# Will this change to a Trainium2 kernel pass its check?

The kernel runs 3 model parts in a row (falcon3, mt5d, qwen306) on the 8 cores of one Trainium2 chip. It is written with Tile and Bass and kept as a source tree under src/, which a build step joins into one file. The check builds it, runs it in the instruction-level simulator with the race detector on, and compares the outputs with a reference. The source before the change passes.

## The change

~~~diff
--- a/src/schedule.py
+++ b/src/schedule.py
@@ -102,9 +102,7 @@
     down.send(k, 1)
     memory.tail(k)
     with Section(k):
-        q_load.keys(k, 0, 8)
-        q_load.front(k)
-        q_load.values(k, 0, 1)
+        q_load.keys(k, 0, 5)
         cross.first(k)
     with Section(k):
         cross.second(k)
@@ -118,7 +116,8 @@
         reduce.add_up(k, 1, 4, k.A)
     with Section(k):
         k.w.hold_for(p.h_all)
-        q_load.values(k, 1, 5)
+        q_load.keys(k, 5, 8)
+        q_load.front(k)
         m_ffn.run(k)
     m_ffn.send(k)
 def qwen306(k):
@@ -135,7 +134,7 @@
     reduce.send(k)
     with Section(k):
         k.w.hold_sent(k.m.next)
-        q_load.values(k, 5, 8)
+        q_load.values(k, 0, 8)
         q_load.rest(k)
         q_qkv.take_x(k, 4)
         warm(k, 7, 4)
~~~

## Review

The diff moves q_load.keys, q_load.front and q_load.values between sections of src/schedule.py around lines 102 to 138. Which sections, holds and sends surround the moved calls, and what runs between the old and new places of each load?

~~~text
$ cat -n src/schedule.py | sed -n '80,159p'
80	        down.product(k, (13,))
81	        factor = p.norm.factors(k.bank[5], p.small[0:32, 15:16])
82	        down.product(k, (14, 15))
83	        k.section.uses("VA", p.small)
84	    with Section(k):
85	        qkv.keys_values(k, factor)
86	    qkv.send(k)
87	    with Section(k):
88	        qkv.query(k, "wq", 4, factor)
89	        memory.turn(k)
90	        warm(k, 1, 2)
91	        memory.project(k)
92	    memory.send(k)
93	    with Section(k):
94	        m_attention.first(k)
95	    with Section(k):
96	        m_attention.second(k)
97	        out.add_to_x(k, "wo", 7)
98	        p.norm.begin(p.x[:], "mt5d_g_c", p.x_in, p.h)
99	        warm(k, 2, 3)
100	        qkv.query(k, "wcq", 1, sums=0)
101	        k.G.wait(p.q_in)
102	    down.send(k, 1)
103	    memory.tail(k)
104	    with Section(k):
105	        q_load.keys(k, 0, 8)
106	        q_load.front(k)
107	        q_load.values(k, 0, 1)
108	        cross.first(k)
109	    with Section(k):
110	        cross.second(k)
111	        out.add_to_x(k, "wco", 1)
112	        p.norm.begin(p.x[:], "mt5d_g_m", p.x_in)
113	        p.norm.scaled(k.bank[2], p.hn[:], (3, 3))
114	        k.section.uses("V", p.hn)
115	    k.x.gather(p.h_all[:], p.hn[:].rearrange("p i n -> p (i n)"), "R p f -> S p R f")
116	    with Section(k):
117	        tables(k, GELU)
118	        reduce.add_up(k, 1, 4, k.A)
119	    with Section(k):
120	        k.w.hold_for(p.h_all)
121	        q_load.values(k, 1, 5)
122	        m_ffn.run(k)
123	    m_ffn.send(k)
124	def qwen306(k):
125	    p = k.q
126	    with Section(k):
127	        tables(k, LN_EXP)
128	        k.pool.memset(p.qrow[:], 0.0)
129	        k.pool.memset(p.sum2[:], 0.0)
130	        p.zeroed = k.G.up(k.pool.memset(p.qpad[:], 0.0))
131	        warm(k, 5, 2)
132	        k.turner.run(k, 16, (0, 1, 2, 3, 7))
133	        reduce.rows(k, (4, 6))
134	        k.section.uses("G", p.qpad, p.qrow, p.sum2)
135	    reduce.send(k)
136	    with Section(k):
137	        k.w.hold_sent(k.m.next)
138	        q_load.values(k, 5, 8)
139	        q_load.rest(k)
140	        q_qkv.take_x(k, 4)
141	        warm(k, 7, 4)
142	        q_qkv.turn(k, *q_qkv.project(k, 5))
143	        warm(k, 7, 5)
144	        full, s2 = q_attention.scores(k)
145	        done = q_attention.rows(k, full, s2)
146	        warm(k, 5, 7)
147	        q_attention.mixed(k, done)
148	        q_ffn.parts(k, p.wo, p.mix, 2, 2, p.part[0], p.mix_in, p.w_in["wo"])
149	    q_ffn.send(k, p.sum1, p.part[0])
150	    k.is_first = k.sp.partition_id() == 0
151	    reduce.store(k)
152	    with Section(k):
153	        m_reduce.run(k, (3, 4))
154	        warm(k, 7, 4)
155	    m_reduce.send(k)
156	    with Section(k):
157	        p.x_in = q_ffn.total(k, p.sum1, 5, p.x)
158	        p.norm.begin(p.x[:], "qwen306_g_m", p.x_in, p.h)
159	        warm(k, 7, 3)
~~~

The printed lines show the loads in three sections: the cross.first section, the one with hold_for(p.h_all) before m_ffn.run, and the qwen306 one with hold_sent(k.m.next). Following the name q_load from the diff: where are keys, values, front and rest defined and called?

~~~text
$ grep -rnE 'q_load|def (keys|values|front|rest|hold_for|hold_sent)\b|keys_in|values_in|\bkc\b|\bvc\b' src
src/schedule.py:9:from src.qwen306 import attention as q_attention, cache, config as q_config, ffn as q_ffn, load as q_load, plan as q_plan, qkv as q_qkv
src/schedule.py:105:        q_load.keys(k, 0, 8)
src/schedule.py:106:        q_load.front(k)
src/schedule.py:107:        q_load.values(k, 0, 1)
src/schedule.py:121:        q_load.values(k, 1, 5)
src/schedule.py:138:        q_load.values(k, 5, 8)
src/schedule.py:139:        q_load.rest(k)
src/qwen306/load.py:14:def keys(k, lo, hi):
src/qwen306/load.py:16:def front(k):
src/qwen306/load.py:19:def values(k, lo, hi):
src/qwen306/load.py:21:def rest(k):
src/common/stream.py:19:    def hold_sent(self, tensor):
src/common/stream.py:23:    def hold_for(self, *tensors):
src/mt5d/memory.py:42:def keys(k, h, lo, hi):
src/mt5d/memory.py:46:def values(k, h, tile):
~~~

The grep puts keys, front, values and rest in src/qwen306/load.py at lines 14 to 21, and hold_sent and hold_for in src/common/stream.py at lines 19 and 23. Which tiles do the four loads fill, and through which queue?

~~~text
$ cat -n src/qwen306/load.py | sed -n '1,50p'
1	def paired(k, name, source):
2	    dst = getattr(k.q, name)
3	    src = k.ins["qwen306_" + source].rearrange("(c p m) n -> p c (m n)", p=128, m=2)
4	    k.q.w_in[name] = [k.w.load(dst, dst[:].rearrange("p (c m) n -> p c (m n)", m=2), src)]
5	def plain(k, name, source):
6	    dst = getattr(k.q, name)
7	    k.q.w_in[name] = [k.w.load(dst, dst[:], k.ins["qwen306_" + source].rearrange("(k p) n -> p k n", p=128))]
8	def past(k, name, source, lo, hi):
9	    dst = getattr(k.q, name)
10	    src = k.ins[source].rearrange("b o (p t) d -> p (b o) (t d)", p=128)
11	    for h in range(lo, hi):
12	        mark = k.w.load(dst, dst[:, 2 * h:2 * h + 2].rearrange("p b t d -> p b (t d)"), src[:, 2 * h:2 * h + 2, :])
13	        k.q.w_in.setdefault(name, []).append(mark)
14	def keys(k, lo, hi):
15	    past(k, "k_rows", "qwen306_k_past", lo, hi)
16	def front(k):
17	    for n in ("wq", "wk", "wv"):
18	        paired(k, n, "w_" + n[1:])
19	def values(k, lo, hi):
20	    past(k, "v_past", "qwen306_v_past", lo, hi)
21	def rest(k):
22	    plain(k, "wo", "w_o")
23	    paired(k, "gate", "w_gate")
24	    paired(k, "up", "w_up")
25	    plain(k, "down", "w_down")
~~~

The same grep puts hold_sent at line 19 and hold_for at line 23 of src/common/stream.py. What does a hold make the loading queue wait for, and to which later loads does it apply?

~~~text
$ cat -n src/common/stream.py | sed -n '1,60p'
1	from src.common.lines import Counter
2	DEPTH = 6
3	class Stream:
4	    def __init__(self, k):
5	        self.k, self.line = k, k.S
6	        self.slots = [Counter(k, f"w{i}") for i in range(DEPTH)]
7	        self.depth, self.marks = 4, []
8	    def load(self, tensor, dst, src):
9	        slot = self.slots[len(self.marks) % DEPTH]
10	        self.line.wait((slot, slot.n))
11	        if len(self.marks) >= self.depth:
12	            self.line.wait(self.marks[-self.depth])
13	        mark = slot.up(self.line.eng.dma_start(out=dst, in_=src), 16)
14	        self.marks.append(mark)
15	        self.k.section.finish(mark, tensor)
16	        return mark
17	    def hold(self, *marks):
18	        self.line.wait(*marks)
19	    def hold_sent(self, tensor):
20	        sp = self.line.eng
21	        sp.clobber_nop([sp.lower_ap(tensor[:])])
22	        self.k.section.uses("P", tensor)
23	    def hold_for(self, *tensors):
24	        sp = self.line.eng
25	        sp.keepalive_nop([sp.lower_ap(t[:]) for t in tensors])
26	        self.k.section.uses("P", *tensors)
27	class Batch:
28	    def __init__(self, k, name, engine):
29	        self.k, self.count, self.tensors, self.engine = k, Counter(k, name), {}, engine
30	    def load(self, tensor, dst, src):
31	        self.count.up(self.engine.dma_start(out=dst, in_=src), 16)
32	        self.tensors[id(tensor)] = tensor
33	    def close(self):
34	        mark = (self.count, self.count.n)
35	        self.k.section.finish(mark, *self.tensors.values())
36	        return mark
~~~

load.py lines 8 to 20 fill k_rows, v_past, wq, wk and wv; stream.py lines 8 to 16 wait for the slot's earlier load and the load four back. Hazards: shared bytes, mark index or count, and S-queue blocking. Where are these tiles placed and read?

~~~text
$ grep -rnE 'k_rows|v_past|w_in\b|h_all|\bm\.next|k\.q\b.*=|qpad|"wq"' src
src/schedule.py:88:        qkv.query(k, "wq", 4, factor)
src/schedule.py:115:    k.x.gather(p.h_all[:], p.hn[:].rearrange("p i n -> p (i n)"), "R p f -> S p R f")
src/schedule.py:120:        k.w.hold_for(p.h_all)
src/schedule.py:130:        p.zeroed = k.G.up(k.pool.memset(p.qpad[:], 0.0))
src/schedule.py:134:        k.section.uses("G", p.qpad, p.qrow, p.sum2)
src/schedule.py:137:        k.w.hold_sent(k.m.next)
src/schedule.py:148:        q_ffn.parts(k, p.wo, p.mix, 2, 2, p.part[0], p.mix_in, p.w_in["wo"])
src/schedule.py:161:        q_ffn.parts(k, p.down, p.hid, 3, 2, p.part[1], hid, p.w_in["down"])
src/schedule.py:172:    k.f, k.m, k.q = plan.Plan(k.arena), m_plan.Plan(k.arena), q_plan.Plan(k.arena)
src/schedule.py:177:    into = (*f.mix_all, *f.x1_all, f.ssq_all, f.x1_own, *f.part_in, m.k_all, *m.v_all, m.ck_all, m.cv_all, m.h_all, m.part_in, m.next_in, q.sum1, q.sum2)
src/qwen306/plan.py:5:        self.w_in = {}
src/qwen306/plan.py:7:        self.v_past = B.take("q_v_past", [128, 16, 4, 128], BF16, (F_FFN2 + 1, Q_ATT))
src/qwen306/plan.py:8:        self.k_rows = B.take("q_k_rows", [128, 16, 4, 128], BF16, (F_FFN2 + 1, Q_QKV))
src/qwen306/plan.py:24:        self.qpad = E.take("q_qpad", [128, 16, 32], BF16, live)
src/qwen306/attention.py:12:            mm = k.pe.matmul(b[32 * j:32 * j + 32, :], p.qpad[:, 4 * j + i, :], p.kT[:, 4 * j + i, :], start=i == 0, stop=i == 3)
src/qwen306/attention.py:16:    k.section.uses("P", p.qrow, p.k, p.qpad, p.kT)
src/qwen306/attention.py:45:        k.P.wait(p.w_in["v_past"][i // 2])
src/qwen306/attention.py:47:            mm = k.pe.matmul(o[:, 2 * i:2 * i + 2], p.v_past[:, i, t, :], p.pT[:, t, 2 * i:2 * i + 2], start=False, stop=t == 3, skip_group_check=True)
src/qwen306/attention.py:50:    k.section.uses("P", p.p, p.pT, p.v, p.v_past, p.mix, c.ident)
src/qwen306/ffn.py:25:    k.P.wait(p.norm.ready, *p.w_in["gate"], *p.w_in["up"])
src/qwen306/cache.py:11:            k.P.wait(free.get(bank), p.w_in["k_rows"][b // 2])
src/qwen306/cache.py:13:                full = k.pe.transpose(ps[:, 128 * t:128 * t + 128], p.k_rows[:, b, t, :], k.c.ident[:])
src/qwen306/cache.py:17:        k.section.uses("P", p.k_rows, k.c.ident)
src/qwen306/load.py:4:    k.q.w_in[name] = [k.w.load(dst, dst[:].rearrange("p (c m) n -> p c (m n)", m=2), src)]
src/qwen306/load.py:7:    k.q.w_in[name] = [k.w.load(dst, dst[:], k.ins["qwen306_" + source].rearrange("(k p) n -> p k n", p=128))]
src/qwen306/load.py:13:        k.q.w_in.setdefault(name, []).append(mark)
src/qwen306/load.py:15:    past(k, "k_rows", "qwen306_k_past", lo, hi)
src/qwen306/load.py:17:    for n in ("wq", "wk", "wv"):
src/qwen306/load.py:20:    past(k, "v_past", "qwen306_v_past", lo, hi)
src/qwen306/qkv.py:7:    k.V.wait(added(k, b, lambda s: k.m.next_in[:, s, :], 96))
src/qwen306/qkv.py:14:    k.section.uses("P", k.m.next_in, k.c.ident)
src/qwen306/qkv.py:27:    k.P.wait(p.norm.ready, *p.w_in["wq"], *p.w_in["wk"], *p.w_in["wv"])
src/qwen306/qkv.py:66:        pad = k.dve.tensor_copy(p.qpad[:, i::4, 2 * i:2 * i + 2], p.q[:, i::4, :])
src/qwen306/qkv.py:68:    k.section.uses("P", p.usq, p.v, p.qpad, p.qrow, c.turn, c.ones_f)
src/common/shards.py:17:        "qwen306_k_past": (None, ALL, None, None), "qwen306_v_past": (None, ALL, None, None),
src/mt5d/plan.py:5:        self.w_in = {}
src/mt5d/plan.py:20:        for n, last in (("wq", M_QKV), ("wk", M_QKV), ("wv", M_QKV), ("wo", M_MID), ("wcq", M_MID)):
src/mt5d/plan.py:29:        self.h_all = B.take("m_h_all", [128, 8, 144], BF16, (M_CO, M_FFN))
src/mt5d/memory.py:6:    k.P.wait(*p.w_in["mem"])
src/mt5d/memory.py:17:    k.P.wait(*p.memT_in, *p.w_in["wck"], *p.w_in["wcv"])
(54 lines in all)
~~~

The grep shows k_rows read in cache.py line 13 after a k.P.wait call with its mark in line 11, v_past in attention.py line 47 after line 45, and both placed in qwen306/plan.py lines 7 and 8. What does cache.py transpose per call, and for how many blocks?

~~~text
$ cat -n src/qwen306/cache.py | sed -n '1,30p'
1	from src.common.arena import BF16
2	class Turner:
3	    def __init__(self, k):
4	        self.next = 0
5	    def run(self, k, count, banks):
6	        p, free = k.q, {}
7	        for i in range(count):
8	            b, bank = self.next, banks[i % len(banks)]
9	            self.next += 1
10	            ps = k.bank[bank].bitcast(BF16)
11	            k.P.wait(free.get(bank), p.w_in["k_rows"][b // 2])
12	            for t in range(4):
13	                full = k.pe.transpose(ps[:, 128 * t:128 * t + 128], p.k_rows[:, b, t, :], k.c.ident[:])
14	            line, copy = (k.A, k.act.copy) if b % 5 in (1, 3) else (k.V, k.dve.tensor_copy)
15	            line.wait(k.P.up(full))
16	            free[bank] = line.up(copy(p.kT[:, b, :], ps[:, 0:512]))
17	        k.section.uses("P", p.k_rows, k.c.ident)
18	        k.section.uses("VA", p.kT, *(k.bank[i] for i in banks))
19	        return list(free.values())
~~~

cache.py line 11 passes k_rows mark b // 2 to k.P.wait before each block, so a mark must exist when run is traced. qwen306/plan.py lines 7 and 8 give the lifetimes. Where do wq, wk, wv and the other qwen306 tiles lie, and from which section to which?

~~~text
$ cat -n src/qwen306/plan.py | sed -n '1,50p'
1	from src.common.arena import BF16, F32
2	from src.common.stages import F_FFN2, M_CO, M_SELF, Q_ATT, Q_FFN, Q_OUT, Q_QKV
3	class Plan:
4	    def __init__(self, a):
5	        self.w_in = {}
6	        B = a.region("B1")
7	        self.v_past = B.take("q_v_past", [128, 16, 4, 128], BF16, (F_FFN2 + 1, Q_ATT))
8	        self.k_rows = B.take("q_k_rows", [128, 16, 4, 128], BF16, (F_FFN2 + 1, Q_QKV))
9	        self.kT = a.region("C", 16).take("q_kT", [128, 16, 512], BF16, (M_SELF, Q_ATT))
10	        D = a.region("D")
11	        self.gate = D.take("q_gate", [128, 8, 384], BF16, (M_SELF, Q_FFN))
12	        self.up = D.take("q_up", [128, 8, 384], BF16, (M_SELF, Q_FFN))
13	        self.sum1 = a.region("X").take("q_sum1", [128, 8, 128], BF16, (M_CO, Q_OUT))
14	        self.sum2 = a.region("B0", 29.5).take("q_sum2", [128, 8, 128], BF16, (M_CO, Q_OUT))
15	        A = a.region("A")
16	        late = (M_SELF, Q_OUT)
17	        self.wq = A.take("q_wq", [128, 8, 256], BF16, late)
18	        self.wk = A.take("q_wk", [128, 8, 128], BF16, late)
19	        self.wv = A.take("q_wv", [128, 8, 128], BF16, late)
20	        self.wo = A.take("q_wo", [128, 2, 1024], BF16, late)
21	        self.down = A.take("q_down", [128, 3, 1024], BF16, late)
22	        E = a.region("E", 0, 8)
23	        live = (M_CO, Q_OUT)
24	        self.qpad = E.take("q_qpad", [128, 16, 32], BF16, live)
25	        self.qrow = E.take("q_qrow", [128, 4, 32], BF16, live)
26	        self.x = E.take("q_x", [128, 8, 16], F32, live)
27	        self.x0 = E.take("q_x0", [128, 8, 16], BF16, live)
28	        self.h = E.take("q_h", [128, 8, 16], BF16, live)
29	        self.hg = E.take("q_hg", [128, 8, 16], F32, live)
30	        self.sq = E.take("q_sq", [128, 8, 16], BF16, live)
31	        self.r = E.take("q_r", [128, 16], F32, live)
32	        self.col = E.take("q_col", [16, 1], F32, live)
33	        self.u, self.usq, self.ur, self.t = (E.take("q_" + n, [128, 48], F32, live) for n in ("u", "usq", "ur", "t"))
34	        self.q = E.take("q_q", [128, 16, 2], BF16, live)
35	        self.k = E.take("q_k", [128, 16], BF16, live)
36	        self.v = E.take("q_v", [16, 128], BF16, live)
37	        self.s2 = E.take("q_s2", [128, 16], F32, live)
38	        self.small = E.take("q_small", [128, 8], F32, live)
39	        self.p = E.take("q_p", [128, 528], BF16, live)
40	        self.pT = E.take("q_pT", [128, 5, 32], BF16, live)
41	        self.mix = E.take("q_mix", [128, 2, 16], BF16, live)
42	        self.part = [E.take(f"q_part{i}", [128, 128], BF16, live) for i in range(2)]
43	        self.g = E.take("q_g", [128, 2, 48], F32, live)
44	        self.act = E.take("q_act", [128, 48], F32, live)
45	        self.hid = E.take("q_hid", [128, 3, 16], BF16, live)
46	        S = a.region("S", 8, 5)
47	        self.y2T = S.take("q_y2T", [128, 8, 16], BF16, (Q_FFN, Q_OUT))
48	        self.y2r = S.take("q_y2r", [16, 1024], BF16, (Q_FFN, Q_OUT))
~~~

q_kT, the tile that run fills, is live from M_SELF in plan.py line 9, before the qwen306 sections, and moved loads only start later within lifetimes beginning at M_SELF or F_FFN2 + 1. Is k.turner run anywhere besides schedule.py line 132, and with what counts?

~~~text
$ grep -rnE 'turner|Turner|\bkeepalive|clobber_nop|k\.w\.(load|depth|hold)|\.depth' src
src/schedule.py:42:                k.w.hold_sent(p.mix[1])
src/schedule.py:53:        k.w.hold_for(p.x1_all[0])
src/schedule.py:58:        k.w.depth = 6
src/schedule.py:72:        k.w.depth = 4
src/schedule.py:73:        k.w.hold(k.f.tile_in[9])
src/schedule.py:120:        k.w.hold_for(p.h_all)
src/schedule.py:132:        k.turner.run(k, 16, (0, 1, 2, 3, 7))
src/schedule.py:137:        k.w.hold_sent(k.m.next)
src/schedule.py:176:    k.turner = cache.Turner(k)
src/qwen306/cache.py:2:class Turner:
src/qwen306/load.py:4:    k.q.w_in[name] = [k.w.load(dst, dst[:].rearrange("p (c m) n -> p c (m n)", m=2), src)]
src/qwen306/load.py:7:    k.q.w_in[name] = [k.w.load(dst, dst[:], k.ins["qwen306_" + source].rearrange("(k p) n -> p k n", p=128))]
src/qwen306/load.py:12:        mark = k.w.load(dst, dst[:, 2 * h:2 * h + 2].rearrange("p b t d -> p b (t d)"), src[:, 2 * h:2 * h + 2, :])
src/common/stream.py:7:        self.depth, self.marks = 4, []
src/common/stream.py:11:        if len(self.marks) >= self.depth:
src/common/stream.py:12:            self.line.wait(self.marks[-self.depth])
src/common/stream.py:21:        sp.clobber_nop([sp.lower_ap(tensor[:])])
src/common/stream.py:25:        sp.keepalive_nop([sp.lower_ap(t[:]) for t in tensors])
src/mt5d/load.py:5:    k.m.w_in[name] = [k.w.load(dst, dst[:, n * i:n * i + n], src[:, n * i:n * i + n]) for i in range(pieces)]
src/mt5d/load.py:10:    k.m.w_in[name] = [k.w.load(dst, rows[:, n * i:n * i + n], src[:, n * i:n * i + n]) for i in range(pieces)]
src/mt5d/load.py:13:    p.w_in["mem"] = [k.w.load(p.mem, p.mem[:, 0, :], ins["mt5d_mem"][0:128, :]),
src/mt5d/load.py:14:                     k.w.load(p.mem, p.mem[0:32, 1, :], ins["mt5d_mem"][128:160, :])]
src/falcon3/load.py:4:    p.x_in = [k.w.load(p.x_rows, p.x_rows[:, t, :], src[:, t, :]) for t in range(2)]
src/falcon3/load.py:17:                p.w_in[n].append(k.w.load(w, w[:, 8 * h:8 * h + 8, :], src[:, 8 * h:8 * h + 8, :]))
src/falcon3/load.py:31:        k.w.load(w, *paired(k, w[:, 8 * h:8 * h + 8, :], "falcon3_w_o", 4 * h, 4 * h + 4))
src/falcon3/load.py:36:        p.ffn_in.setdefault(group, []).append(k.w.load(w, *paired(k, w[:], "falcon3_w_" + n, 2 * group, 2 * group + 2)))
src/falcon3/load.py:39:    k.f.down_in = [k.w.load(k.f.down, k.f.down[:, j, :], src[:, j, :]) for j in range(8)]
~~~

k.turner.run stands at schedule.py line 132 alone, after all key loads in program order under both versions. The values now all load in the attention section. attention.py lines 45 and 47 wait for and read v_past: is each block covered by its own mark, and what stands ahead on P?

~~~text
$ cat -n src/qwen306/attention.py | sed -n '1,60p'
1	from src.common import softmax
2	from src.common.arena import BF16
3	from src.common.kernel import ALU, X
4	from src.qwen306.config import SCALE
5	def scores(k):
6	    p, c = k.q, k.c
7	    b, n = k.bank[6], k.bank[7]
8	    k.P.wait(p.k_in, p.pad_in)
9	    new = k.P.up(k.pe.matmul(n[:, 0:16], p.qrow[:].rearrange("p j n -> p (j n)"), p.k[:], start=True, stop=True))
10	    for i in range(4):
11	        for j in range(4):
12	            mm = k.pe.matmul(b[32 * j:32 * j + 32, :], p.qpad[:, 4 * j + i, :], p.kT[:, 4 * j + i, :], start=i == 0, stop=i == 3)
13	    full = k.P.up(mm)
14	    k.V.wait(new)
15	    s2 = k.V.up(k.dve.tensor_tensor(p.s2[:], n[:, 0:16], c.pair[:], ALU.add))
16	    k.section.uses("P", p.qrow, p.k, p.qpad, p.kT)
17	    k.section.uses("V", p.s2, c.pair, n)
18	    return full, s2
19	def rows(k, full, s2):
20	    p = k.q
21	    b = k.bank[6]
22	    m, m2, r, r2 = (p.small[:, i:i + 1] for i in range(4))
23	    k.V.wait(s2)
24	    k.dve.reduce_max(m2, p.s2[:], X)
25	    k.V.wait(full)
26	    ready = softmax.shift(k, m, SCALE, k.V.up(k.dve.reduce_max(m, b[:], X)), m2)
27	    softmax.exps(k, p.p[:, 0:512], b[:], m, SCALE, r, ready)
28	    exps = softmax.exps(k, p.p[:, 512:528], p.s2[:], m, SCALE, r2, ready)
29	    return softmax.divide(k, p.p[:], r, exps, r2)
30	def mixed(k, done):
31	    p, c = k.q, k.c
32	    b = k.bank[0].bitcast(BF16)
33	    k.P.wait(done)
34	    k.pe.transpose(b[0:16, 512:640], p.p[:, 512:528], c.ident[:])
35	    for t in range(4):
36	        full = k.pe.transpose(b[:, 128 * t:128 * t + 128], p.p[:, 128 * t:128 * t + 128], c.ident[:])
37	    k.V.wait(k.P.up(full))
38	    k.dve.tensor_copy(p.pT[0:16, 4, :].rearrange("p (j n) -> p j n", j=4), b[0:16, 512:640].rearrange("p (j n) -> p j n", j=4)[:, :, 0:8])
39	    turned = k.V.up(k.dve.tensor_copy(p.pT[:, 0:4, :].rearrange("p t (j n) -> p t j n", j=4),
40	                                      b[:, 0:512].rearrange("p (t j n) -> p t j n", t=4, j=4)[:, :, :, 0:8]))
41	    k.P.wait(turned)
42	    o = k.bank[1]
43	    k.pe.matmul(o[:, 0:32], p.v[:], p.pT[0:16, 4, :], start=True, stop=False, skip_group_check=True)
44	    for i in range(16):
45	        k.P.wait(p.w_in["v_past"][i // 2])
46	        for t in range(4):
47	            mm = k.pe.matmul(o[:, 2 * i:2 * i + 2], p.v_past[:, i, t, :], p.pT[:, t, 2 * i:2 * i + 2], start=False, stop=t == 3, skip_group_check=True)
48	    k.V.wait(k.P.up(mm))
49	    p.mix_in = k.V.up(k.dve.tensor_copy(p.mix[:], o[:, 0:32].rearrange("p (b g) -> p g b", g=2)))
50	    k.section.uses("P", p.p, p.pT, p.v, p.v_past, p.mix, c.ident)
51	    k.section.uses("AV", p.small, k.bank[0], o, k.bank[6])
~~~

attention.py line 45 waits per pair of blocks with indices 0 to 7, matching values(k, 0, 8). Still open: what section.finish and uses, called in stream.py line 15 and here, do when a tile is loaded in two sections or within its reading section. Where are they defined, with B1, Counter and gather?

~~~text
$ grep -rnE 'class Section|def (uses|finish|gather|wait|up|take|region|__exit__|__enter__)\b|"B1?"|F_FFN2\b.*=|M_CO\b.*=|class Counter' src
src/qwen306/plan.py:6:        B = a.region("B1")
src/common/stages.py:1:F_FRONT, F_ATT, F_WO, F_WO2, F_FFN, F_FFN2, F_DOWN, F_DOWN2 = range(8)
src/common/stages.py:2:M_QKV, M_SELF, M_MID, M_CROSS, M_CO, M_FFN, M_OUT = range(8, 15)
src/common/arena.py:3:REGIONS = {"K": 7, "A": 48, "B0": 32, "B1": 32, "C": 32, "D": 15, "E": 18, "S": 21, "X": 2.5}
src/common/arena.py:26:    def region(self, name, at=0.0, size=None):
src/common/arena.py:35:    def take(self, name, shape, dtype, live):
src/common/lines.py:1:class Counter:
src/common/lines.py:5:    def up(self, ins, by=1):
src/common/lines.py:13:    def wait(self, *marks):
src/common/lines.py:21:class Section:
src/common/lines.py:24:    def __enter__(self):
src/common/lines.py:31:    def finish(self, mark, *tensors):
src/common/lines.py:34:    def uses(self, engines, *tensors):
src/common/lines.py:37:    def __exit__(self, *exc):
src/common/exchange.py:20:    def gather(self, dst, src, pattern, block=False):
src/falcon3/plan.py:13:        B = a.region("B0"), a.region("B1")
src/falcon3/ffn.py:46:def finish(k, behind):
~~~

The grep points to Counter at line 1 and Section at line 21 of src/common/lines.py; B1 also serves falcon3/plan.py, whose lifetimes end before these loads if arena bounds hold, still unseen. How do Section, finish and uses order engines, and how does up bind counts?

~~~text
$ cat -n src/common/lines.py | sed -n '1,70p'
1	class Counter:
2	    def __init__(self, k, name):
3	        self.sem, self.n, self.base = k.tc.alloc_semaphore(name), 0, 0
4	        k.counters.append(self)
5	    def up(self, ins, by=1):
6	        ins.then_inc(self.sem, by)
7	        self.n += by
8	        return self, self.n
9	class Line(Counter):
10	    def __init__(self, k, eng, name):
11	        super().__init__(k, name)
12	        self.eng, self.seen, self.name = eng, {}, name
13	    def wait(self, *marks):
14	        for m in marks:
15	            if m is None:
16	                continue
17	            who, n = m
18	            if n > who.base and n > self.seen.get(who, 0):
19	                self.eng.wait_ge(who.sem, n - who.base)
20	                self.seen[who] = n
21	class Section:
22	    def __init__(self, k):
23	        self.k, self.done, self.rest = k, {}, {}
24	    def __enter__(self):
25	        for c in self.k.counters:
26	            c.base = c.n
27	        self.body = self.k.tc.tile_critical(done=self.done)
28	        self.body.__enter__()
29	        self.k.section = self
30	        return self
31	    def finish(self, mark, *tensors):
32	        who, n = mark
33	        self.done.setdefault((who.sem, n - who.base), []).extend(t[:] for t in tensors)
34	    def uses(self, engines, *tensors):
35	        for t in tensors:
36	            self.rest.setdefault(id(t), (t, set()))[1].update(engines)
37	    def __exit__(self, *exc):
38	        if exc[0] is None:
39	            for c in self.k.counters:
40	                if c.n > c.base:
41	                    self.finish((c, c.n))
42	            for t, engines in self.rest.values():
43	                lines = [getattr(self.k, e) for e in engines]
44	                lines = [c for c in lines if c.n > c.base]
45	                assert lines, f"no engine of {engines} has a mark here: {t.name}"
46	                for c in lines:
47	                    self.finish((c, c.n), t)
48	        self.k.section = None
49	        return self.body.__exit__(*exc)
~~~

lines.py line 18 drops waits for marks of earlier sections, so k_rows, wq, wk and wv in the turner and attention sections rely on tile_critical with done from line 33; marks of values are now live waits there. What do the docs say tile_critical orders across sections, and when semaphores clear?

~~~text
$ grep -rnE 'tile_critical|done=|critical section|keepalive_nop|clobber_nop' docs
(library or docs, not printed)
~~~

The docs lines, in 02-tile.md around 118 to 149, showed that Tile does not order a section body's own instructions against each other, that a tile under several done keys is finished only when all are reached, and that values count from section entry. They did not show the clearing rule. arena.py and tile_critical's source stay unread, so does the change leave any access without an order?

## Verdict

1. Key pairs 5 to 7 and wq, wk, wv move behind hold_for(p.h_all); value pairs 0 to 4 move behind hold_sent(k.m.next), where pairs 5 to 7 already stood. Loads only become later.
2. Memory: plan.py 7-8 and 16-19 begin these lifetimes at F_FFN2 + 1 and M_SELF, so later starts stay inside. The arena and earlier occupants were not read; that part is weighed as open but unlikely.
3. Key and front reads: the grep for turner shows one run, schedule.py 132, after both key loads. lines.py 18 drops earlier-section marks there (cache.py 11), so order comes from done. stream.py 15 lists k_rows under each load's mark, and the docs finish a tile when all its keys are reached.
4. Value reads: load.py 11-13 appends marks 0 to 7 in order. attention.py 45 waits for mark i // 2 before line 47, now a live wait because n exceeds base.
5. Counts: the attention section has 8 + 4 = 12 loads on six slots. stream.py 10 waits for a slot's earlier load before the next when both lie in one section. The clearing between sections was not read and is open.
6. Blocking, the weightiest risk: P waits at attention.py 45 for loads behind hold_sent, but the waits that load itself emits (stream.py 10 and 12) are for older loads, and m_ffn.send (schedule.py 123) precedes the hold (line 137). No cycle appears in the lines read. Likely passes.

Forecast: passes.

## The check

~~~text
tile_stack_falcon3_mt5d_qwen306.py: 41 modules, 1740 lines
Relative error of output 0 in the simulator: 4.502e-03
Relative error of output 1 in the simulator: 7.207e-03
Relative error of output 2 in the simulator: 7.343e-03
1 passed
~~~

## What the pass rests on

The check passed and reported no unordered access, with relative errors of 4.502e-03, 7.207e-03 and 7.343e-03. The change makes the waits at attention.py line 45 for value pairs 0 to 4 live, since lines.py line 18 dropped them while those loads lay in earlier sections. Does the kernel fail when P skips exactly those five waits?

attention.py line 45 makes P wait for each value pair before line 47 reads it. Before the change, pairs 0 to 4 were loaded in earlier sections, and lines.py line 18 emitted no wait for them. Now all eight pairs load in the reading section, where Tile does not order the body's own instructions against each other. Skipping the wait for i below 10 leaves the DMA writes of pairs 0 to 4 unordered with the matmuls that read those pairs. The race detector should then report a data race, unless a read arrives before its load.

~~~diff
--- a/src/qwen306/attention.py
+++ b/src/qwen306/attention.py
@@ -42,7 +42,8 @@
     o = k.bank[1]
     k.pe.matmul(o[:, 0:32], p.v[:], p.pT[0:16, 4, :], start=True, stop=False, skip_group_check=True)
     for i in range(16):
-        k.P.wait(p.w_in["v_past"][i // 2])
+        if i >= 10:
+            k.P.wait(p.w_in["v_past"][i // 2])
         for t in range(4):
             mm = k.pe.matmul(o[:, 2 * i:2 * i + 2], p.v_past[:, i, t, :], p.pT[:, t, 2 * i:2 * i + 2], start=False, stop=t == 3, skip_group_check=True)
     k.V.wait(k.P.up(mm))
~~~

Data race: the race detector likely raises RaceCondition on q_v_past between a value load's DMA write and a PE matmul read at attention.py's value product, after a build that succeeds.

~~~text
tile_stack_falcon3_mt5d_qwen306.py: 41 modules, 1741 lines
E   concourse.bass_interp.WorkerRaceCondition: Worker process crashed during simulation: 1 (exit code 1), 2 (exit code 1), 3 (exit code 1), 4 (exit code 1), 5 (exit code 1), 6 (exit code 1), 7 (exit code 1), 8 (exit code 1)
E   Worker 1 raised bass_rust.RaceCondition: Single-core race (core 0)
E   READ(timed_kernel/q_v_past_232) without proper synchronization with prior op WRITE(timed_kernel/q_v_past_232) that updates w2 to 176, but this READ only waited on w2 >= 160. The prior op is SDMA packets on HWDGE queue of SP (qSPDynamicHW) engines 0,1,2,3,4,5,6,7,8,9,10,11,12,13,14,15 (#63 on engine 0).
E   Prior Instruction I-2799 :  SP DMACopy wait:S[w2]>=160 out=[dt.bfloat16@timed_kernel/q_v_past_232_set:[[8192, 128], [512, 2], [1, 512]]] in=[dt.bfloat16@qwen306_v_past_set:[[512, 128], [65536, 2], [1, 512]]] queue=qSPDynamicHW mode=Copy oob_is_err=True cce_op=AluOpType.bypass single_packet=False ant_dge_precooked=True  update:S[w2]+=16 layer=timed_kernel
E   Current Instruction I-2989 :  PE Matmult out=[dt.float32@bank1_set:[[512, 128], [1, 2]]] in=[dt.bfloat16@timed_kernel/q_pT_263_set:[[160, 128], [1, 2]], dt.bfloat16@timed_kernel/q_v_past_232_set:[[8192, 128], [1, 128]]] start_tensor_calc=False stop_tensor_calc=False tile_size=(128, 128) tile_position=(0, 0)  layer=timed_kernel
E   Prior WRITE AP: PhysicalAccessPattern(ap=[[8192, 128], [512, 2], [1, 512]], offset=0, dtype=dt.bfloat16, dynamic_ap_info=None, memref='timed_kernel/q_v_past_232', memsetref='timed_kernel/q_v_past_232_set', shape_register=None, bass_ap=None)
E   Current READ AP: PhysicalAccessPattern(ap=[[8192, 128], [1, 128]], offset=0, dtype=dt.bfloat16, dynamic_ap_info=None, memref='timed_kernel/q_v_past_232', memsetref='timed_kernel/q_v_past_232_set', shape_register=None, bass_ap=None)
E   Shadow view of prior WRITE:1851
E   Shadow view of current READ:487
E   Prior Instruction Traceback:
E     File "test_sim_stack_falcon3_mt5d_qwen306.py", line 1161, in test_tile_stack_falcon3_mt5d_qwen306
E       _rtest()
E     File "test_sim_stack_falcon3_mt5d_qwen306.py", line 867, in test_tile_stack_falcon3_mt5d_qwen306
E       _ret = tile_stack_falcon3_mt5d_qwen306_kernel(tc, ins, outs)
E     File "src/main.py:6, in tile_stack_falcon3_mt5d_qwen306_kernel
E       schedule__run(tc, ins, outs)
E     File "src/schedule.py:181, in schedule__run
E       schedule__qwen306(k)
E     File "src/schedule.py:137, in schedule__qwen306
E       qwen306_load__values(k, 0, 8)
E     File "src/qwen306/load.py:20, in qwen306_load__values
E       qwen306_load__past(k, "v_past", "qwen306_v_past", lo, hi)
E     File "src/qwen306/load.py:12, in qwen306_load__past
E       mark = k.w.load(dst, dst[:, 2 * h:2 * h + 2].rearrange("p b t d -> p b (t d)"), src[:, 2 * h:2 * h + 2, :])
E     File "src/common/stream.py:13, in load
E       mark = slot.up(self.line.eng.dma_start(out=dst, in_=src), 16)
E   Current Instruction Traceback:
E     File "test_sim_stack_falcon3_mt5d_qwen306.py", line 1161, in test_tile_stack_falcon3_mt5d_qwen306
E       _rtest()
E     File "test_sim_stack_falcon3_mt5d_qwen306.py", line 867, in test_tile_stack_falcon3_mt5d_qwen306
E       _ret = tile_stack_falcon3_mt5d_qwen306_kernel(tc, ins, outs)
E     File "src/main.py:6, in tile_stack_falcon3_mt5d_qwen306_kernel
E       schedule__run(tc, ins, outs)
E     File "src/schedule.py:181, in schedule__run
E       schedule__qwen306(k)
E     File "src/schedule.py:146, in schedule__qwen306
E       qwen306_attention__mixed(k, done)
E     File "src/qwen306/attention.py:48, in qwen306_attention__mixed
E       mm = k.pe.matmul(o[:, 2 * i:2 * i + 2], p.v_past[:, i, t, :], p.pT[:, t, 2 * i:2 * i + 2], start=False, stop=t == 3, skip_group_check=True)
E   caused by RuntimeError: in instruction I-2989: OpDebugInfo(OpDebugInfoData { op_name: None, tensorizer_id: None, filename: Some("tile_stack_falcon3_mt5d_qwen306.py"), lineno: Some(1309), bass_funcname: Some("qwen306_attention__mixed"), kernel_name: Some("test_tile_stack_falcon3_mt5d_qwen306:timed_kernel"), 
E   (The other workers' errors are in this exception's `raised`, and on stderr.)
1 failed
~~~

## Why

The pass rests in part on src/qwen306/attention.py line 45, where P waits for each v_past pair's mark before the matmuls at line 47. The change loads all eight pairs in the reading section, so src/common/lines.py line 18 no longer drops the waits for pairs 0 to 4 as marks from earlier sections. With those five waits skipped, the run ended in RaceCondition: a PE read of q_v_past at offset 0, in pair 0, had waited only for w2 >= 160, while the SP queue's write raised w2 to 176. The runs do not isolate pairs 1 to 4, the moved keys, the moved front loads or the holds. In the two passing versions, each value pair loaded in its reading section had a wait on its mark ahead of its matmuls; the version lacking five such waits raced.

Read before the verdict: src/schedule.py:80-159, src/qwen306/load.py:1-50, src/common/stream.py:1-60, src/qwen306/cache.py:1-30, src/qwen306/plan.py:1-50, src/qwen306/attention.py:1-60, src/common/lines.py:1-70.
